# Will this change to a Trainium2 kernel pass its check?

The kernel runs 3 model parts in a row (eva02, sana, gemma270) on the 8 cores of one Trainium2 chip. It is written with Tile and Bass and kept as a source tree under src/, which a build step joins into one file. The check builds it, runs it in the instruction-level simulator with the race detector on, and compares the outputs with a reference. The source before the change passes.

## The change

~~~diff
--- a/src/common/env.py
+++ b/src/common/env.py
@@ -17,7 +17,7 @@
         self.rows = RowBias(tc, arena, "rows", "rows", 0, 2496, [
             ("e_b_down", 0, 0, e("b_down")), ("s_b_mdown", 0, 1344, s("b_mdown")), ("e_b_up", 32, 0, e("b_up")), ("s_b_v", 32, 1344, s("b_v")),
             ("e_b_o", 64, 0, e("b_o")), ("s_b_o", 64, 1344, s("b_o")), ("e_b_gate", 96, 0, e("b_gate")), ("s_b_k", 96, 1344, s("b_k"))])
-        self.expanded = None
+        self.expanded = self.h2 = self.normed = None
         self.sems, self.norms = {}, {n: scratch(arena, n, 4160 + 256 * i) for i, n in enumerate(NORMS)}
     def sem(self, name):
         if name not in self.sems:
--- a/src/eva02/attention.py
+++ b/src/eva02/attention.py
@@ -12,28 +12,30 @@
     pr.finish((K, 1))
     pr.turn((Q, 0))
     env.stream.pump(s, 14, after=(s.pe, pr.last))
-    pr.matmuls((V, 0), range(6))
+    pr.matmuls((V, 0), range(2))
     pr.turn((K, 1))
-    pr.finish((V, 0), range(6, 8))
-    pr.matmuls((Q, 1), range(4))
-    for u in ((K, 0), (K, 1), (Q, 0)):
+    pr.matmuls((V, 0), range(2, 5))
+    for u in ((K, 0), (Q, 0)):
         s.pe.wait(*pr.turned[u])
     mx.unit(0, 0, 0, [pr.read[K, 1]])
-    mx.unit(0, 1, 1, [pr.read[V, 0], pr.read[Q, 0]])
+    pr.finish((V, 0), range(5, 8))
+    mx.unit(1, 0, 1, [pr.read[V, 0], pr.read[Q, 0]])
+    pr.matmuls((Q, 1), range(4))
+    mx.unit(2, 0, 0)
     pr.finish((Q, 1), range(4, 8))
-    mx.unit(1, 0, 0)
-    pr.matmuls((V, 1), range(4))
+    mx.unit(3, 0, 1)
+    pr.matmuls((V, 1), range(3))
     pr.turn((Q, 1), on_pool=True)
-    mx.unit(1, 1, 1)
-    pr.finish((V, 1), range(4, 8))
+    s.pe.wait(*pr.turned[K, 1])
+    mx.unit(0, 1, 0)
+    pr.finish((V, 1), range(3, 8))
     env.stream.give(s, pr.load, pr.last)
     cache.load_values(env, s, t, s.pe, pr.last)
-    mx.unit(2, 0, 0)
+    mx.unit(1, 1, 1)
     pr.values(0, 6, pr.free[6])
-    mx.unit(2, 1, 1)
+    mx.unit(2, 1, 0)
     pr.values(1, 4, [pr.read[V, 1], pr.read[Q, 1]])
     s.pe.wait(*pr.free[7][0])
-    mx.unit(3, 0, 0)
     warm(7, 3)
     mx.unit(3, 1, 1)
     warm(7, 8)
@@ -57,7 +59,7 @@
     warm(7, 2)
     mix.divide(0, 2, end, on_act=False)
     end = mix.chunk(1, 3, rows, between=lambda r: warm(7, 3) if r == 1 else None)
-    warm(0, 8)
+    warm(0, 12)
     for i in range(2):
         s.hold_all([mix.s_read[i][0], (s.pe, s.pe.n)], env.arena.pairs[i])
     mix.divide(1, 3, end, on_act=True)
--- a/src/eva02/gate.py
+++ b/src/eva02/gate.py
@@ -1,11 +1,14 @@
 from src.common.ops import FN, MULT
 ORDER = (((0, 0), 2), ((0, 1), 3), ((1, 0), 0), ((1, 1), 1), ((0, 2), 2), ((1, 2), 3))
-def run(env, s, t):
+def products(env, s, t, loads, first, last):
     nc, ar, c = env.nc, env.arena, env.consts
-    a = s.act.sig(nc.scalar.copy(t["x2"][:], ar.pairs[0][:, :]))
-    s.hold(s.act, a, t["x2"])
-    loads, silu, hid, read, last = {}, {}, {}, {0: [(s.act, a)]}, {}
-    for n, ((tile, j), pair) in enumerate(ORDER):
+    silu, hid, read = {}, {}, {}
+    if first == 0:
+        s.act.wait(*env.normed)
+        a = s.act.sig(nc.scalar.copy(t["x2"][:], ar.pairs[0][:, :]))
+        s.hold(s.act, a, t["x2"], ar.pairs[0])
+    for n in range(first, last):
+        (tile, j), pair = ORDER[n]
         src, banks, done = t[("h2T", "h2T_par")[tile]], (2 * pair, 2 * pair + 1), []
         if j not in loads:
             loads[j] = [env.stream.take(s) for _ in range(2)]
@@ -15,13 +18,15 @@
             env.rows.open(c.ones, ar.bank(banks[i])[:, 0:448], ("e_b_gate", "e_b_up")[i], slice(j * 448, j * 448 + 448))
         for i in range(2):
             for k in range(8):
+                if first == 0:
+                    s.pe.wait(*env.h2[k])
                 v = nc.tensor.matmul(ar.bank(banks[i])[:, 0:448], src[:, k, :], loads[j][i][1][:, k, :], start=False, stop=k == 7)
             done.append(s.pe.sig(v))
             if tile:
                 env.stream.give(s, loads[j][i][0], done[i])
         out = t["hid"][:, tile, j * 448:j * 448 + 448]
         s.act.wait(s.pe, done[0])
-        if n > 2:
+        if n - 3 in hid:
             s.act.wait(s.dve, hid[n - 3])
         silu[n] = s.act.sig(nc.scalar.activation(out=t["silu"][:, n % 3], in_=ar.bank(banks[0])[:, 0:448], func=FN.Silu))
         s.dve.wait(s.pe, done[1])
@@ -29,11 +34,12 @@
         hid[n] = s.dve.sig(nc.vector.tensor_tensor(out=out, in0=ar.bank(banks[1])[:, 0:448], in1=t["silu"][:, n % 3], op=MULT))
         s.dve.wait(s.dve, hid[n])
         stat = s.dve.sig(nc.vector.bn_stats(out=t["stat"][:, tile, 6 * j:6 * j + 6], in_=out))
-        read[pair] = last[pair] = [(s.act, silu[n]), (s.dve, hid[n])]
-    for pair, readers in last.items():
-        for r in readers:
-            s.hold(*r, ar.pairs[pair])
-    s.hold(s.dve, stat, t["stat"], t["hid"])
-    nc.scalar.preload_act_table_set("abs_reciprocal_sqrt_and_small")
-    s.uses(t["h2T"], t["h2T_par"], t["silu"], c.half, env.rows.tile)
+        read[pair] = [(s.act, silu[n]), (s.dve, hid[n])]
+    for pair, readers in read.items():
+        s.hold_all(readers, ar.pairs[pair])
+    s.hold(s.dve, stat, t["stat"], t["hid"], t["silu"])
+def rest(env, s, t, loads):
+    products(env, s, t, loads, 2, 6)
+    env.nc.scalar.preload_act_table_set("abs_reciprocal_sqrt_and_small")
+    s.uses(t["h2T"], t["h2T_par"], env.consts.half, env.rows.tile)
 
--- a/src/eva02/hidden.py
+++ b/src/eva02/hidden.py
@@ -31,7 +31,7 @@
 def down_partner(env, s, t):
     nc, ar = env.nc, env.arena
     m, ready = scalars(env, s, t)
-    spin(nc, s, ar, 6, env.consts.ident, t["h2T"][:].rearrange("p a b -> p (a b)")[:, 0:512], 14, [])
+    spin(nc, s, ar, 6, env.consts.ident, t["h2T"][:].rearrange("p a b -> p (a b)")[:, 0:512], 7, [])
     par = turned(env, s, t, 1, m[1], ready[1], [4, 5], [], (s.act, s.dve))
     par.pair(0)
     par.pair(1)
--- a/src/eva02/layer.py
+++ b/src/eva02/layer.py
@@ -11,11 +11,11 @@
     ex.swap("mix", t["own"][:], t["mix"][:])
     env.stream.settle()
     with section("e_out") as s:
-        mlp_in.run(env, s, t)
+        loads = mlp_in.run(env, s, t)
     ex.to_partner("h_mlp", t["h2T_par"][:], t["h2T"][:])
     env.stream.settle()
     with section("e_gate") as s:
-        gate.run(env, s, t)
+        gate.rest(env, s, t, loads)
     ex.to_partner("stats", t["stat_par"][:], t["stat"][:])
     env.stream.settle()
     with section("e_down") as s:
--- a/src/eva02/mlp_in.py
+++ b/src/eva02/mlp_in.py
@@ -1,6 +1,7 @@
 from src.common.norm import RowNorm
 from src.common.turn import Turner
 from src.common.warm import spin
+from src.eva02.gate import products
 def open_residual(env, s, t):
     nc, ar, c = env.nc, env.arena, env.consts
     env.rows.wait(s)
@@ -36,10 +37,13 @@
     got = Turner(nc, s, ar, env.consts.ident, tiles, [2, 3, 6, 7], lanes=(s.act, s.dve)).all()
     for i, x in enumerate(got[1::2]):
         s.hold(*x, t["h2T"], ar.pairs[(1, 1, 3, 3)[i]])
-    s.hold(*q[3], pair)
+    env.h2, env.normed = got, q[3]
     nc.scalar.preload_act_table_set("silu_and_others")
 def run(env, s, t):
     open_residual(env, s, t)
     second_norm(env, s, t, out_projection(env, s, t))
+    loads = {}
+    products(env, s, t, loads, 0, 2)
     s.uses(t["own"], t["x_own"], t["xh_m"], env.consts.half, env.vec_a.cols, env.rows.tile)
+    return loads
 
--- a/src/eva02/own_norm.py
+++ b/src/eva02/own_norm.py
@@ -1,6 +1,6 @@
 import concourse.bass as bass
 from src.common.norm import RowNorm
-from src.common.ops import ADD
+from src.common.ops import ADD, MULT
 from src.common.warm import spin
 def loads(env, s, t, g):
     nc, c = env.nc, env.consts
@@ -56,11 +56,9 @@
     turn(1)
     statistics(3)
     env.vec_n.transpose(s, c.ident, ready, 7)
-    gains(env, s, t, 0, 2)
     turn(2)
-    gains(env, s, t, 2, 4)
     turn(3)
-    gains(env, s, t, 4, 8)
+    gains(env, s, t)
     done = biases(env, s, t)
     table(env, s, t, 0)
     table(env, s, t, 1)
@@ -80,12 +78,12 @@
     s.dve.wait(s.pe, p)
     s.uses(t["bias16"], env.stream.slot(0))
     return s.dve.sig(nc.vector.tensor_tensor(out=t["bias"][:], in0=ar.bank(6)[:, 0:3], in1=v.cols[:, 16:19], op=ADD))
-def gains(env, s, t, k0, k1):
+def gains(env, s, t):
     nc, v, w = env.nc, env.vec_n, env.stream.peek(0)
-    s.act.wait_dma(*env.stream.landed(0))
-    s.act.wait(s.dve, v.ready)
-    for k in range(k0, k1):
-        s.act.sig(nc.scalar.mul(t["w_gain"][:, :, k, :], w[:, :, k, :], v.cols[:, k:k + 1]))
+    s.dve.wait_dma(*env.stream.landed(0))
+    s.dve.wait(s.dve, v.ready)
+    for k in range(8):
+        s.dve.sig(nc.vector.tensor_scalar(out=t["w_gain"][:, :, k, :], in0=w[:, :, k, :], scalar1=v.cols[:, k:k + 1], scalar2=None, op0=MULT))
 def expand(env, s, t):
     nc = env.nc
     s.pool.wait_dma(env.sem("angles"), 64)
--- a/src/sana/layer.py
+++ b/src/sana/layer.py
@@ -11,9 +11,16 @@
     mx = attend.mix(env, s, t, q, bd)
     norm = mlp.out_projection(env, s, t, mx)
     free = cache.turn_keys(env, s, t, 3, [0, 1, 2])
-    mlp.second_norm(env, s, t, norm, free)
+    h2 = mlp.second_norm(env, s, t, norm, free)
+    mlp.keep_residual(env, s, t)
+    env.nc.scalar.preload_act_table_set("gelu_apprx_tanh_and_others")
+    up = []
+    own = mlp.up(env, s, t, 0, t["h2T_s"], up, (0, 1, 2), [], False, h2)
+    s.hold(*own[7], env.arena.pairs[0])
+    s.hold(*own[11], env.arena.pairs[1], t["hidT_s"])
     s.uses(*(t[n] for n in ("xh_s", "hT_s", "every", "qT", "bd", "mix_s", "mixT", "rden", "y")))
     s.uses(env.consts.half, env.vec_b.cols, env.rows.tile)
+    return up
 def enter_section(env, t, ex, loads):
     with env.lanes.section("s_enter") as s:
         enter.run(env, s, t, hidden.down_own(env, s, t, loads))
@@ -21,27 +28,25 @@
     env.stream.settle()
 def attention_section(env, t, ex):
     with env.lanes.section("s_attention") as s:
-        attention(env, s, t)
+        up = attention(env, s, t)
     ex.to_partner("h2_s", t["h2T_s_par"][:], t["h2T_s"][:])
     env.stream.settle()
-def mlp_sections(env, t, ex):
+    return up
+def mlp_sections(env, t, ex, up):
     section, nc = env.lanes.section, env.nc
     with section("s_up") as s:
-        nc.scalar.preload_act_table_set("gelu_apprx_tanh_and_others")
-        up, down, x3 = [], [], mlp.keep_residual(env, s, t)
-        own = mlp.up(env, s, t, 0, t["h2T_s"], up, (0, 1, 2), [], False)
-        par = mlp.up(env, s, t, 1, t["h2T_s_par"], up, (3, 4, 5), [x3[2]], True)
-        done = mlp.down(env, s, t, 1, down, (6, 7, 0), par, False, [own[3]])
+        down = []
+        par = mlp.up(env, s, t, 1, t["h2T_s_par"], up, (4, 5, 6), [], True)
+        done = mlp.down(env, s, t, 1, down, (7, 0, 1), par, False, [])
         for n in range(3):
             cols, lane = slice(n * 384, n * 384 + 384), (s.dve, s.act, s.dve)[n]
             lane.wait(s.pe, done[n])
-            src = env.arena.bank((6, 7, 0)[n])[:, 0:384]
+            src = env.arena.bank((7, 0, 1)[n])[:, 0:384]
             v = lane.sig(nc.scalar.copy(t["part_s"][:, cols], src) if lane is s.act else nc.vector.tensor_copy(t["part_s"][:, cols], src))
             s.hold(lane, v, t["part_s"], env.arena.pairs[3], env.arena.pairs[0])
         nc.scalar.preload_act_table_set("abs_reciprocal_sqrt_and_small")
-        s.hold(*own[11], env.arena.pairs[1], env.arena.pairs[0])
-        s.hold(*par[11], env.arena.pairs[1], env.arena.pairs[2], t["hidT_s"])
-        s.uses(t["h2T_s"], t["h2T_s_par"], env.vec_b.cols)
+        s.hold(*par[11], env.arena.pairs[2], env.arena.pairs[3], t["hidT_s"])
+        s.uses(t["h2T_s_par"], env.vec_b.cols)
     ex.to_partner("part_s", t["part_s_in"][:], t["part_s"][:])
     env.stream.settle()
     with section("s_down") as s:
--- a/src/sana/mlp.py
+++ b/src/sana/mlp.py
@@ -22,20 +22,23 @@
     q = [norm.apply(xh[:, n * 384:n * 384 + 384], ar.bank(5 + n)[:, 0:384]) for n in range(3)]
     tiles = [(xh[:, k * 128:k * 128 + 128], q[k // 3], v("s_g_m", k), v("s_b_m", k), t["h2T_s"][:, k, :]) for k in range(9)]
     got = Turner(nc, s, ar, env.consts.ident, tiles, [3, 4, 0, 1, 2], free, lanes=(s.act, s.dve)).all()
-    s.hold(*q[2], ar.pairs[2], ar.pairs[3])
     for i, bank in enumerate((3, 4, 0, 1, 2)):
         s.hold(*got[min(2 * i + 1, 8)], ar.pairs[bank // 2], t["h2T_s"])
+    s.act.wait(*q[2])
+    return got
 def keep_residual(env, s, t):
     out = []
     for n in range(3):
         out.append((s.act, s.act.sig(env.nc.scalar.copy(t["x3"][:, n * 384:n * 384 + 384], env.arena.bank(5 + n)[:, 0:384]))))
-    s.hold(*out[2], t["x3"])
+    s.hold(*out[2], t["x3"], env.arena.pairs[2], env.arena.pairs[3])
     return out
-def up(env, s, t, tile, src, loads, banks, free, give):
+def up(env, s, t, tile, src, loads, banks, free, give, ready=()):
     nc, ar, v, got, width = env.nc, env.arena, env.vec_b, [], lambda m: 128 if m < 11 else 32
     for w in free:
         s.pe.wait(*w)
     for k in range(9):
+        for x in ready[k:k + 1]:
+            s.pe.wait(*x)
         if k % 2 == 0 and len(loads) < 5:
             loads.append(env.stream.take(s))
         w = loads[k // 2][1][:, k % 2]
--- a/src/schedule.py
+++ b/src/schedule.py
@@ -33,9 +33,9 @@
         ex = exchange.Exchange(env.tc, cc)
         sana_layer.enter_section(env, t, ex, eva02_layer.run(env, t, ex))
         y0.send(ex)
-        sana_layer.attention_section(env, t, ex)
+        up = sana_layer.attention_section(env, t, ex)
         y0.store(ex)
-        sana_layer.mlp_sections(env, t, ex)
+        sana_layer.mlp_sections(env, t, ex, up)
         y1.send(ex)
         y1.store(ex)
         gemma_layer.attention_section(env, t, ex)
~~~

## Review

The diff moves mlp.up for tile 0 into the s_attention section and hands it the list from mlp.second_norm as ready, indexed by k. What does the changed area of src/sana/mlp.py do with banks, waits and the nine k steps, and what order does Turner's result get used in?

~~~text
$ cat -n src/sana/mlp.py | sed -n '1,75p'
1	from src.common.norm import RowNorm
2	from src.common.ops import ADD, FN
3	from src.common.turn import Turner
4	from src.common.warm import spin
5	def out_projection(env, s, t, mx):
6	    nc, ar = env.nc, env.arena
7	    norm = RowNorm(env, s, "s_m", 1e-5)
8	    loads = [env.stream.take(s) for _ in range(3)]
9	    for n in range(3):
10	        for k in range(9):
11	            s.pe.wait(*mx[k])
12	            v = nc.tensor.matmul(ar.bank(5 + n)[:, 0:384], t["mixT"][:, k, :], loads[k // 3][1][:, k % 3, n * 384:n * 384 + 384], start=False, stop=k == 8)
13	        p = s.pe.sig(v)
14	        norm.chunk(ar.bank(5 + n)[:, 0:384], (s.pe, p))
15	    for n, _ in loads:
16	        env.stream.give(s, n, p)
17	    norm.finish()
18	    spin(nc, s, ar, 0, env.consts.ident, t["mixT"][:].rearrange("p a b -> p (a b)")[:, 0:512], 4, [])
19	    return norm
20	def second_norm(env, s, t, norm, free):
21	    nc, ar, xh, v = env.nc, env.arena, t["xh_s"], env.vec_b
22	    q = [norm.apply(xh[:, n * 384:n * 384 + 384], ar.bank(5 + n)[:, 0:384]) for n in range(3)]
23	    tiles = [(xh[:, k * 128:k * 128 + 128], q[k // 3], v("s_g_m", k), v("s_b_m", k), t["h2T_s"][:, k, :]) for k in range(9)]
24	    got = Turner(nc, s, ar, env.consts.ident, tiles, [3, 4, 0, 1, 2], free, lanes=(s.act, s.dve)).all()
25	    s.hold(*q[2], ar.pairs[2], ar.pairs[3])
26	    for i, bank in enumerate((3, 4, 0, 1, 2)):
27	        s.hold(*got[min(2 * i + 1, 8)], ar.pairs[bank // 2], t["h2T_s"])
28	def keep_residual(env, s, t):
29	    out = []
30	    for n in range(3):
31	        out.append((s.act, s.act.sig(env.nc.scalar.copy(t["x3"][:, n * 384:n * 384 + 384], env.arena.bank(5 + n)[:, 0:384]))))
32	    s.hold(*out[2], t["x3"])
33	    return out
34	def up(env, s, t, tile, src, loads, banks, free, give):
35	    nc, ar, v, got, width = env.nc, env.arena, env.vec_b, [], lambda m: 128 if m < 11 else 32
36	    for w in free:
37	        s.pe.wait(*w)
38	    for k in range(9):
39	        if k % 2 == 0 and len(loads) < 5:
40	            loads.append(env.stream.take(s))
41	        w = loads[k // 2][1][:, k % 2]
42	        for m in list(range(8)) + ([11, 8, 9, 10] if k == 8 else [8, 9, 10, 11]):
43	            p = width(m)
44	            ps = ar.bank(banks[m // 4])[0:p, m % 4 * 128:m % 4 * 128 + 128]
45	            x = nc.tensor.matmul(ps, w[:, m * 128:m * 128 + p], src[:, k, :], start=k == 0 and m % 4 == 0, stop=k == 8 and m in (3, 7, 10))
46	        n = s.pe.sig(x)
47	        if give and (k % 2 or k == 8):
48	            env.stream.give(s, loads[k // 2][0], n)
49	    s.act.wait(s.pe, n)
50	    for m in range(12):
51	        p = width(m)
52	        ps = ar.bank(banks[m // 4])[0:p, m % 4 * 128:m % 4 * 128 + 128]
53	        a = s.act.sig(nc.scalar.activation(out=t["hidT_s"][0:p, tile, m, :], in_=ps, func=FN.Gelu_apprx_tanh, bias=v("s_b_mup", m)[0:p], scale=1.0))
54	        got.append((s.act, a))
55	    return got
56	def down(env, s, t, tile, loads, banks, hid, bias, free):
57	    nc, ar, done = env.nc, env.arena, {}
58	    for w in free:
59	        s.pe.wait(*w)
60	    for n in range(3):
61	        if bias:
62	            env.rows.open(env.consts.ones, ar.bank(banks[n])[:, 0:384], "s_b_mdown", slice(n * 384, n * 384 + 384))
63	    for k in range(12):
64	        if k % 3 == 0 and len(loads) < 4:
65	            loads.append(env.stream.take(s))
66	        if hid:
67	            s.pe.wait(*hid[k])
68	        p = 128 if k < 11 else 32
69	        for n in range(3):
70	            x = nc.tensor.matmul(ar.bank(banks[n])[:, 0:384], t["hidT_s"][0:p, tile, k, :], loads[k // 3][1][0:p, k % 3, n * 384:n * 384 + 384], start=not bias and k == 0, stop=k == 11)
71	            if k == 11:
72	                done[n] = s.pe.sig(x)
73	    return done
~~~

In src/sana/mlp.py, step k=0 of up (lines 38 to 45) would start all three of its banks, 0, 1 and 2 for the moved call, with, of the ready list, just ready[0] waited for; line 24 gives Turner the banks 3, 4, 0, 1, 2. Where is Turner defined, and which other places use it?

~~~text
$ grep -rnE Turner src
src/sana/mlp.py:3:from src.common.turn import Turner
src/sana/mlp.py:24:    got = Turner(nc, s, ar, env.consts.ident, tiles, [3, 4, 0, 1, 2], free, lanes=(s.act, s.dve)).all()
src/sana/enter.py:3:from src.common.turn import Turner
src/sana/enter.py:25:    return Turner(nc, s, ar, env.consts.ident, tiles, [6, 7, 3], before, lanes=(s.act, s.dve)).all()
src/sana/attend.py:2:from src.common.turn import Turner
src/sana/attend.py:76:    return Turner(nc, s, ar, env.consts.ident, tiles, [3, 4], bd, lanes=(s.act, s.dve)).all()
src/common/turn.py:2:class Turner:
src/eva02/hidden.py:2:from src.common.turn import Turner
src/eva02/hidden.py:27:    return Turner(nc, s, env.arena, env.consts.ident, tiles, banks, free, lanes)
src/eva02/mlp_in.py:2:from src.common.turn import Turner
src/eva02/mlp_in.py:36:    got = Turner(nc, s, ar, env.consts.ident, tiles, [2, 3, 6, 7], lanes=(s.act, s.dve)).all()
~~~

The grep showed class Turner at src/common/turn.py line 2. Which tiles share a bank there, which engine copies each tile out, what does got hold per entry, and does PE itself wait for the copies of banks 0, 1 and 2 before up could start them?

~~~text
$ cat -n src/common/turn.py | sed -n '1,40p'
1	from src.common.ops import ADD, FN, MULT
2	class Turner:
3	    def __init__(self, nc, s, arena, ident, tiles, banks, free=(), lanes=None):
4	        self.nc, self.s, self.arena, self.ident, self.tiles, self.banks = nc, s, arena, ident, tiles, banks
5	        self.got, self.readers, self.free, self.lanes = [], {}, free, lanes or (s.dve, s.act)
6	    def pair(self, i):
7	        nc, s, bank = self.nc, self.s, self.banks[i % len(self.banks)]
8	        for w in self.readers.get(bank, self.free):
9	            s.pe.wait(*w)
10	        part = self.tiles[2 * i:2 * i + 2]
11	        for j, (src, ready, *_) in enumerate(part):
12	            s.pe.wait(*ready)
13	            p = src.shape[-1]
14	            v = nc.tensor.transpose(self.arena.bank16(bank)[0:p, j * 128:j * 128 + 128], src, self.ident)
15	        n = s.pe.sig(v)
16	        lane = self.lanes[i % len(self.lanes)]
17	        lane.wait(s.pe, n)
18	        for j, (src, ready, g, b, dst) in enumerate(part):
19	            ps = self.arena.bank16(bank)[0:src.shape[-1], j * 128:j * 128 + 128]
20	            if lane is s.act:
21	                v = nc.scalar.activation(out=dst, in_=ps, func=FN.Identity, scale=g, bias=b) if g is not None else nc.scalar.copy(dst, ps)
22	            elif g is not None:
23	                v = nc.vector.tensor_scalar(out=dst, in0=ps, scalar1=g, scalar2=b, op0=MULT, op1=ADD)
24	            else:
25	                v = nc.vector.tensor_copy(dst, ps)
26	            self.got.append((lane, lane.sig(v)))
27	        self.readers[bank] = [self.got[-1]]
28	    def all(self):
29	        for i in range(-(-len(self.tiles) // 2)):
30	            self.pair(i)
31	        return self.got
~~~

turn.py lines 6 to 27: PE waits for a bank's copies just when that bank comes round again; of nine tiles, 4 and 5 lie in bank 0, 6 and 7 in bank 1, 8 in bank 2. Open hazards: up's k=0 overwrites those banks before got[4] to got[8]; hidT_s, x3, x2, hid and silu may share bytes; stream order; bank views. Where are these tiles and views set?

~~~text
$ grep -rnE '"?(hidT_s|x3|hid|silu|w_gain|x2)"|def bank|def pair|self\.pairs|def scratch' src
src/main.py:11:    spec |= {n: (PAIR,) for n in ("eva02_b_gate", "eva02_b_up", "eva02_g_hid", "eva02_b_hid", "sana_b_mup")}
src/sana/layer.py:43:        s.hold(*par[11], env.arena.pairs[1], env.arena.pairs[2], t["hidT_s"])
src/sana/layer.py:51:        x = s.dve.sig(nc.vector.tensor_tensor(out=t["x3"][:], in0=t["x3"][:], in1=t["part_s_in"][:], op=ADD))
src/sana/layer.py:57:            y.append((s.dve, s.dve.sig(nc.vector.tensor_tensor(out=t["y1"][:, cols], in0=t["x3"][:, cols], in1=env.arena.bank(2 + n)[:, 0:384], op=ADD))))
src/sana/layer.py:60:        s.uses(t["x3"], t["part_s_in"], t["hidT_s"], env.rows.tile, env.consts.half, *env.arena.pairs[1:4])
src/sana/mlp.py:31:        out.append((s.act, s.act.sig(env.nc.scalar.copy(t["x3"][:, n * 384:n * 384 + 384], env.arena.bank(5 + n)[:, 0:384]))))
src/sana/mlp.py:32:    s.hold(*out[2], t["x3"])
src/sana/mlp.py:53:        a = s.act.sig(nc.scalar.activation(out=t["hidT_s"][0:p, tile, m, :], in_=ps, func=FN.Gelu_apprx_tanh, bias=v("s_b_mup", m)[0:p], scale=1.0))
src/sana/mlp.py:70:            x = nc.tensor.matmul(ar.bank(banks[n])[:, 0:384], t["hidT_s"][0:p, tile, k, :], loads[k // 3][1][0:p, k % 3, n * 384:n * 384 + 384], start=not bias and k == 0, stop=k == 11)
src/sana/plan.py:13:    "x3": ([128, 1152], F32, "work", 26752),
src/sana/plan.py:14:    "hidT_s": ([128, 2, 12, 128], BF16, "work", 31360),
src/sana/enter.py:79:    s.uses(*(t[n] for n in ("xh_s", "kk", "vv", "bd", "part_in", "x2")), env.vec_b.cols, env.consts.half)
src/common/turn.py:6:    def pair(self, i):
src/common/norm.py:2:def scratch(arena, name, at):
src/common/arena.py:13:        self.pairs = [ctx.enter_context(nc.psum_tensor(f"pair{i}", [128, 1024], F32)) for i in range(4)]
src/common/arena.py:23:    def bank(self, i):
src/common/arena.py:24:        return self.pairs[i // 2][:, i % 2 * 512:i % 2 * 512 + 512]
src/common/arena.py:25:    def bank16(self, i):
src/common/env.py:14:        self.vec_a = Vectors(tc, arena, "vec_a", 1856, [("e_" + n, e(n)) for n in ("g_m", "b_m", "g_hid", "b_hid")]
src/common/exchange.py:4:NAMES = ("h0", "h1", "h2", "h3", "mix", "h_mlp", "stats", "part", "states", "h2_s", "part_s", "tokens", "x2", "parts", "y0", "y1")
src/gemma270/layer.py:16:    ex.gather("x2", t["x2_all"][:], t["x2_g"][:].rearrange("p k b -> p (k b)"))
src/eva02/project.py:11:        self.w = t["w_gain"]
src/eva02/gate.py:5:    a = s.act.sig(nc.scalar.copy(t["x2"][:], ar.pairs[0][:, :]))
src/eva02/gate.py:6:    s.hold(s.act, a, t["x2"])
src/eva02/gate.py:22:        out = t["hid"][:, tile, j * 448:j * 448 + 448]
src/eva02/gate.py:26:        silu[n] = s.act.sig(nc.scalar.activation(out=t["silu"][:, n % 3], in_=ar.bank(banks[0])[:, 0:448], func=FN.Silu))
src/eva02/gate.py:29:        hid[n] = s.dve.sig(nc.vector.tensor_tensor(out=out, in0=ar.bank(banks[1])[:, 0:448], in1=t["silu"][:, n % 3], op=MULT))
src/eva02/gate.py:36:    s.hold(s.dve, stat, t["stat"], t["hid"])
src/eva02/gate.py:38:    s.uses(t["h2T"], t["h2T_par"], t["silu"], c.half, env.rows.tile)
src/eva02/plan.py:9:    "w_gain": ([128, 3, 8, 128], BF16, "work", 23552),
src/eva02/plan.py:18:    "x2": ([128, 1024], F32, "work", 0),
src/eva02/plan.py:20:    "silu": ([128, 3, 448], BF16, "work", 6144),
src/eva02/plan.py:21:    "hid": ([128, 2, 1344], BF16, "work", 8832),
src/eva02/attention.py:64:    names = ("a0", "a1", "a2", "a3", "b0", "b1", "b2", "b3", "w_gain", "bias", "raw", "trig", "turn_a", "turn_b", "qk", "val", "probs", "m_row", "max_part", "max_neg", "max_t", "recip", "mix")
src/eva02/hidden.py:18:    nc, v, hid, h = env.nc, env.vec_a, t["hid"][:, tile], []
src/eva02/hidden.py:26:        tiles.append((hid[:, k * 128:k * 128 + w], h[k], v("e_g_hid", k)[0:w], v("e_b_hid", k)[0:w], t["hidT"][0:w, tile, k, :]))
src/eva02/hidden.py:62:    s.hold(s.pe, last[1], t["hid"], t["h2T"])
src/eva02/hidden.py:79:    return s.dve.sig(env.nc.vector.tensor_tensor(out=t["x2"][:], in0=t["x2"][:], in1=t["part_in"][:], op=ADD))
src/eva02/hidden.py:84:    return s.dve.sig(env.nc.vector.tensor_tensor(out=t["y"][:, c5], in0=t["x2"][:, c5], in1=env.arena.bank(2 + ch), op=ADD))
src/eva02/own_norm.py:69:    s.uses(t["x4"], t["xh"], t["x_own"], t["w_gain"], t["bias"], env.rows.tile, t["angles"], t["expand"], t["trig"], ar.pairs[3], ar.pairs[2])
(41 lines in all)
~~~

The grep put x3 at work offset 26752 and hidT_s at 31360 in src/sana/plan.py, and arena.py lines 23 to 25 make bank i half of pair i//2. Since the change writes x3 and hidT_s inside s_attention, does another tile of that section, such as y, xh_s, qT, mixT or h2T_s, lie on those bytes?

~~~text
$ cat -n src/sana/plan.py | sed -n '1,60p'
1	from src.common.ops import BF16, F32
2	PLAN = {
3	    "xh_s": ([128, 1152], BF16, "work", 0),
4	    "state": ([128, 297], BF16, "work", 2304),
5	    "rden": ([128, 3, 12], F32, "work", 2912),
6	    "hT_s": ([128, 9, 128], BF16, "work", 4096),
7	    "kk": ([128, 1152], BF16, "work", 6400),
8	    "vv": ([128, 36, 33], BF16, "work", 8704),
9	    "mix_s": ([128, 1152], BF16, "work", 11104),
10	    "mixT": ([128, 9, 128], BF16, "work", 13408),
11	    "bd": ([128, 9, 132], BF16, "work", 15712),
12	    "qT": ([128, 9, 128], BF16, "work", 22144),
13	    "x3": ([128, 1152], F32, "work", 26752),
14	    "hidT_s": ([128, 2, 12, 128], BF16, "work", 31360),
15	    "h2T_s": ([128, 9, 128], BF16, "work", 37888),
16	    "part_s": ([128, 1152], BF16, "work", 11104),
17	    "y1": ([128, 1152], BF16, "work", 22144),
18	    "every": ([128, 8, 297], BF16, "land", 6336),
19	    "h2T_s_par": ([128, 9, 128], BF16, "land", 11104),
20	    "part_s_in": ([128, 1152], BF16, "land", 13408),
21	}
~~~

The earlier grep put x2 at work offset 0, silu at 6144 and hid at 8832 in src/eva02/plan.py. Since the change writes them inside e_out, does own, x_own, xh_m or another tile of that section lie on those bytes?

~~~text
$ cat -n src/eva02/plan.py | sed -n '1,40p'
1	from src.common.ops import BF16, F32
2	PLAN = {
3	    "trig": ([128, 2, 1024], BF16, "work", 0),
4	    "expand": ([128, 2, 1024], BF16, "work", 4096),
5	    "angles": ([128, 2, 8, 32], BF16, "work", 8192),
6	    "raw": ([128, 3, 1024], BF16, "work", 9216),
7	    "x4": ([128, 4, 1024], BF16, "work", 15360),
8	    "xh": ([128, 2, 1024], BF16, "work", 9216),
9	    "w_gain": ([128, 3, 8, 128], BF16, "work", 23552),
10	    "turn_a": ([128, 2, 512], F32, "work", 15360),
11	    "turn_b": ([128, 2, 512], F32, "work", 19456),
12	    "probs": ([128, 6, 2, 512], BF16, "work", 23552),
13	    "recip": ([128, 512], F32, "work", 35840),
14	    "x_own": ([128, 1024], BF16, "work", 39936),
15	    "xh_m": ([128, 1024], BF16, "work", 37888),
16	    "bias": ([128, 3], F32, "work", 44032),
17	    "bias16": ([128, 8], BF16, "work", 44064),
18	    "x2": ([128, 1024], F32, "work", 0),
19	    "h2T": ([128, 8, 128], BF16, "work", 4096),
20	    "silu": ([128, 3, 448], BF16, "work", 6144),
21	    "hid": ([128, 2, 1344], BF16, "work", 8832),
22	    "hidT": ([128, 2, 11, 128], BF16, "work", 14208),
23	    "y": ([128, 1152], BF16, "work", 19840),
24	    "part_out": ([128, 1024], BF16, "work", 37888),
25	    "stat": ([128, 2, 18], F32, "work", 24192),
26	    "stat_all": ([128, 2, 2, 18], F32, "work", 24352),
27	    "own": ([128, 8, 128], BF16, "land", 0),
28	    "h2T_par": ([128, 8, 128], BF16, "land", 2048),
29	    "part_in": ([128, 1024], BF16, "land", 4096),
30	    "stat_par": ([128, 2, 18], F32, "land", 6144),
31	    "val": ([128, 8, 128], BF16, "cache", 18432),
32	    "qk": ([128, 2, 1024], BF16, "cache", 20480),
33	    "m_row": ([128, 1024], BF16, "cache", 24576),
34	    "mix": ([128, 8, 128], BF16, "cache", 26624),
35	    "max_part": ([128, 8, 2, 2], F32, "cache", 28672),
36	    "max_neg": ([128, 2, 8], BF16, "cache", 28800),
37	    "max_t": ([128, 4, 2], F32, "cache", 28864),
38	}
39	PLAN |= {f"{h}{i}": ([128, 8, 128], BF16, "cache", 8192 * n + 2048 * i) for n, h in enumerate("ab") for i in range(4)}
~~~

x3 fills 26752 to 31360 and hidT_s 31360 to 37504, x2 0 to 4096, silu 6144 to 8832, hid 8832 to 14208; in work no tile of those sections printed so far meets them. The bank 0 hazard stands. Where are take, give, settle, hold, section and wait set, so a hidden PE wait could be found?

~~~text
$ grep -rnE 'def (take|give|settle|hold|hold_all|section|wait|wait_dma|sig|uses|landed|pump)\b' src
src/common/rowbias.py:12:    def wait(self, s):
src/common/stream.py:32:    def pump(self, s, upto=None, after=None):
src/common/stream.py:52:    def landed(self, n):
src/common/stream.py:54:    def take(self, s):
src/common/stream.py:60:    def give(self, s, n, count):
src/common/stream.py:64:    def settle(self):
src/common/lanes.py:5:    def sig(self, inst):
src/common/lanes.py:9:    def wait(self, other, n):
src/common/lanes.py:13:    def wait_dma(self, sem, n):
src/common/lanes.py:21:    def hold(self, lane, n, *tensors):
src/common/lanes.py:23:    def hold_all(self, waits, *tensors):
src/common/lanes.py:26:    def uses(self, *tensors):
src/common/lanes.py:42:    def section(self, name):
~~~

The grep pointed to src/common/lanes.py lines 5 to 42 for wait, sig, hold and section, and to stream.py line 54 for take. Does lane.wait stop the engine for just the count named, is hold only an end-of-section release or a wait in the section, and is there an implicit order between PE and ACT?

~~~text
$ cat -n src/common/lanes.py | sed -n '1,75p'
1	from contextlib import contextmanager
2	class Lane:
3	    def __init__(self, eng, sem):
4	        self.eng, self.sem, self.n, self.seen = eng, sem, 0, {}
5	    def sig(self, inst):
6	        inst.then_inc(self.sem, 1)
7	        self.n += 1
8	        return self.n
9	    def wait(self, other, n):
10	        if n > self.seen.get(id(other), 0):
11	            self.seen[id(other)] = n
12	            self.eng.wait_ge(other.sem, n)
13	    def wait_dma(self, sem, n):
14	        self.eng.wait_ge(sem, n)
15	class Section:
16	    def __init__(self, nc, sems):
17	        self.pe, self.act, self.dve, self.pool = (
18	            Lane(e, s) for e, s in zip((nc.tensor, nc.scalar, nc.vector, nc.gpsimd), sems)
19	        )
20	        self.done, self.all, self.late, self.norm_read = {}, [], [], {}
21	    def hold(self, lane, n, *tensors):
22	        self.done.setdefault((lane.sem, n), []).extend(t[:] for t in tensors)
23	    def hold_all(self, waits, *tensors):
24	        for w in waits:
25	            self.hold(*w, *tensors)
26	    def uses(self, *tensors):
27	        self.all.extend(tensors)
28	    def close(self):
29	        for tensor, given in self.late:
30	            if not given():
31	                self.hold(self.pe, self.pe.n, tensor)
32	        lanes = [x for x in (self.pe, self.act, self.dve, self.pool) if x.n]
33	        for x in lanes:
34	            self.hold(x, x.n, *self.all)
35	        return self.done
36	class Lanes:
37	    def __init__(self, tc):
38	        self.tc = tc
39	        self.sets = [[tc.alloc_semaphore(f"{e}{i}") for e in ("pe", "act", "dve", "pool")] for i in range(2)]
40	        self.turn = 0
41	    @contextmanager
42	    def section(self, name):
43	        s = Section(self.tc.nc, self.sets[self.turn])
44	        self.turn ^= 1
45	        done = {}
46	        with self.tc.tile_critical(name=name, done=done):
47	            yield s
48	            done.update(s.close())
~~~

lanes.py lines 9 to 14: a wait covers just the named count, and hold (21 to 22) records tensors under a lane's count, handed over when the section closes, without adding a wait. Still open are the stream slots: both layers now take loads in one section and give them in the next. Do take, give and settle in stream.py, found at lines 54 to 64, permit that, and does take add any PE wait?

~~~text
$ cat -n src/common/stream.py | sed -n '1,80p'
1	from src.common.arena import BF16, SLOTS, SLOT
2	class Load:
3	    def __init__(self, shape, parts):
4	        self.shape, self.parts = shape, parts
5	class Stream:
6	    def __init__(self, tc, arena):
7	        self.nc, self.arena = tc.nc, arena
8	        self.filled = [tc.alloc_semaphore(f"filled{i}") for i in range(SLOTS)]
9	        self.level = [0] * SLOTS
10	        self.slots = [arena.place(f"slot{i}", [128, SLOT // 2], BF16, "ring", i * SLOT) for i in range(SLOTS)]
11	        self.fences = {}
12	        self.loads, self.issued, self.taken, self.credit, self.target = [], 0, 0, {}, {}
13	    def add(self, loads):
14	        self.loads += loads
15	    def fence(self, name):
16	        self.fences[name] = len(self.loads)
17	    def lift(self, name, s, lane, count):
18	        del self.fences[name]
19	        self.pump(s, after=(lane, count))
20	    def slot(self, n):
21	        return self.slots[n % SLOTS]
22	    def view(self, n):
23	        shape = self.loads[n].shape
24	        size = 1
25	        for d in shape:
26	            size *= d
27	        flat = self.slot(n)[:, 0:size]
28	        if len(shape) == 1:
29	            return flat
30	        names = " ".join("abc"[:len(shape)])
31	        return flat.rearrange(f"p ({names}) -> p {names}", **dict(zip("abc", shape)))
32	    def pump(self, s, upto=None, after=None):
33	        if after:
34	            self.nc.sync.wait_ge(after[0].sem, after[1])
35	        while self.issued < min([upto or len(self.loads), len(self.loads), *self.fences.values()]):
36	            n = self.issued
37	            if n >= SLOTS:
38	                if n - SLOTS not in self.credit:
39	                    return
40	                lane, count = self.credit[n - SLOTS]
41	                if lane is not None:
42	                    self.nc.sync.wait_ge(lane.sem, count)
43	            view = self.view(n)
44	            for pick, src in self.loads[n].parts:
45	                self.nc.sync.dma_start(out=pick(view), in_=src).then_inc(self.filled[n % SLOTS], 16)
46	                self.level[n % SLOTS] += 16
47	            self.target[n] = self.level[n % SLOTS]
48	            s.hold(s.pe, max(s.pe.n, 1), self.slot(n))
49	            self.issued += 1
50	    def peek(self, n):
51	        return self.view(n)
52	    def landed(self, n):
53	        return self.filled[n % SLOTS], self.target[n]
54	    def take(self, s):
55	        n = self.taken
56	        self.taken += 1
57	        s.pe.wait_dma(self.filled[n % SLOTS], self.target[n])
58	        s.late.append((self.slot(n), lambda: n in self.credit))
59	        return n, self.view(n)
60	    def give(self, s, n, count):
61	        self.credit[n] = (s.pe, count)
62	        s.hold(s.pe, count, self.slot(n))
63	        self.pump(s)
64	    def settle(self):
65	        self.credit = {n: (None, 0) for n in self.credit}
66	def by_rows(src, k0, k1, pick=lambda v: v, cols=None, step=1):
67	    src = src[:, :] if cols is None else src[:, cols]
68	    out = []
69	    for k in range(k0, k1, step):
70	        n = min(step, k1 - k)
71	        part = src[k * 128:(k + n) * 128, :].rearrange("(k p) c -> p k c", k=n)
72	        out.append((lambda v, a=k - k0, b=k - k0 + n: pick(v)[:, a:b], part))
73	    return out
~~~

stream.py lines 54 to 59: take adds a DMA wait on PE for the slot alone, and a slot not given is held at section close, so carried loads are permitted. Nothing printed makes PE wait for got[4] to got[8] before step k=0 of up; the changed up waits for them at steps 4 to 8. Whether such an overwrite is reported turns on the simulator: where does lib handle races in PSUM?

~~~text
$ grep -rnE '[Rr]ace.?([Dd]etect|[Cc]ondition)|data race|race_detect' lib/concourse
(library or docs, not printed)
~~~

The grep pointed to lib/concourse/race_detector.pyi for the detector and to bass.py line 1412, where the parameter detect_race_conditions defaults to True. Does the detector judge accesses by happens-before clocks, so that an overwrite with no semaphore path from the reader is raised whatever the simulated times are?

~~~text
$ cat -n lib/concourse/race_detector.pyi | sed -n '36,115p'
(library or docs, not printed)
~~~

race_detector.pyi lines 44 to 49: unordered access to one PSUM bank by two engines in one quadrant is a reported conflict, even without byte overlap. One comparable move is open, in e_out, where gate.products starts banks 4 to 7 (ORDER pairs 2 and 3). Who else uses banks 4 to 7 in mlp_in.py, and is each waited for first?

~~~text
$ cat -n src/eva02/mlp_in.py | sed -n '1,49p'
1	from src.common.norm import RowNorm
2	from src.common.turn import Turner
3	from src.common.warm import spin
4	def open_residual(env, s, t):
5	    nc, ar, c = env.nc, env.arena, env.consts
6	    env.rows.wait(s)
7	    s.pe.wait_dma(env.sem("x_own"), 16)
8	    env.vec_a.transpose(s, c.ident, 0, 7)
9	    env.vec_b.transpose(s, c.ident, 0, 6)
10	    for ch in range(2):
11	        c5 = slice(ch * 512, ch * 512 + 512)
12	        env.rows.open(c.ones, ar.bank(ch), "e_b_o", c5)
13	        nc.tensor.matmul(ar.bank(ch), c.ident, t["x_own"][:, c5], start=False, stop=False)
14	    spin(nc, s, ar, 2, c.ident, t["x_own"][:, 0:512], 6, [])
15	def out_projection(env, s, t):
16	    nc, ar = env.nc, env.arena
17	    norm = RowNorm(env, s, "e_m", 1e-6)
18	    loads = [env.stream.take(s) for _ in range(3)]
19	    for ch in range(2):
20	        c5 = slice(ch * 512, ch * 512 + 512)
21	        for k in range(8):
22	            v = nc.tensor.matmul(ar.bank(ch), t["own"][:, k, :], loads[k // 3][1][:, k % 3, c5], start=False, stop=k == 7)
23	        p = s.pe.sig(v)
24	        norm.chunk(ar.bank(ch), (s.pe, p))
25	    for n, _ in loads:
26	        env.stream.give(s, n, p)
27	    norm.finish()
28	    spin(nc, s, ar, 2, env.consts.ident, t["own"][:].rearrange("p a b -> p (a b)")[:, 0:512], 8, [])
29	    return norm
30	def second_norm(env, s, t, norm):
31	    s.act.wait(s.dve, env.vec_a.ready)
32	    s.dve.wait(s.dve, env.vec_a.ready)
33	    nc, ar, xh, v, pair = env.nc, env.arena, t["xh_m"], env.vec_a, env.arena.pairs[0]
34	    q = [norm.apply(xh[:, i * 256:i * 256 + 256], pair[:, i * 256:i * 256 + 256]) for i in range(4)]
35	    tiles = [(xh[:, k * 128:k * 128 + 128], q[k // 2], v("e_g_m", k), v("e_b_m", k), t["h2T"][:, k, :]) for k in range(8)]
36	    got = Turner(nc, s, ar, env.consts.ident, tiles, [2, 3, 6, 7], lanes=(s.act, s.dve)).all()
37	    for i, x in enumerate(got[1::2]):
38	        s.hold(*x, t["h2T"], ar.pairs[(1, 1, 3, 3)[i]])
39	    s.hold(*q[3], pair)
40	    nc.scalar.preload_act_table_set("silu_and_others")
41	def run(env, s, t):
42	    open_residual(env, s, t)
43	    second_norm(env, s, t, out_projection(env, s, t))
44	    s.uses(t["own"], t["x_own"], t["xh_m"], env.consts.half, env.vec_a.cols, env.rows.tile)
~~~

mlp_in.py line 36 gives Turner banks 2, 3, 6 and 7 in e_out; the n=0 loop of gate.products waits for env.h2[0] to [7] before n=1 opens pair 3, so pair 3 is closed there. Open: the mx.unit order, w_gain on DVE, the changed spin and warm counts. Does the check report the unordered overwrite of PSUM banks 0, 1 and 2 in s_attention?

## Verdict

1. The change moves mlp.up for tile 0 from s_up into s_attention, after second_norm, keep_residual and a preload, and hands it Turner's list got as ready.
2. Before, the section boundary ordered the two: mlp.py lines 26 to 27 held the banks until got, and up ran in the next section. Now, of Turner's copies, up makes PE wait for ready[k] alone, at step k.
3. By turn.py lines 6 to 27 and mlp.py line 24, tiles 4 and 5 lie in bank 0 (ACT copies), 6 and 7 in bank 1 (DVE), 8 in bank 2 (ACT). PE waits for a bank's copies just when Turner reuses the bank; banks 0, 1 and 2 are not reused.
4. Step k=0 of up (mlp.py lines 42 to 45) writes all three banks after ready[0], an ACT copy from bank 3. That count precedes got[4] on ACT and orders no DVE copy. take adds a DMA wait (stream.py line 57), hold no wait (lanes.py lines 21 to 22). PE's overwrite is thus unordered with the reads of got[4] to got[8]. race_detector.pyi lines 44 to 49 name this conflict.
5. Closed: x3, hidT_s, x2, silu and hid against the two plans; carried stream loads (stream.py lines 54 to 64); pair 3 in e_out.
6. Open: attention's mx.unit order, w_gain on DVE, spins. Step 4 weighs most: data race.

Forecast: data race.

## The check

~~~text
tile_stack_eva02_sana_gemma270.py: 42 modules, 1753 lines
E   concourse.bass_interp.WorkerRaceCondition: Worker process crashed during simulation: 1 (exit code 1), 2 (exit code 1), 3 (exit code 1), 4 (exit code 1), 5 (exit code 1), 6 (exit code 1), 7 (exit code 1), 8 (exit code 1)
E   Worker 1 raised bass_rust.PsumBankConflict: PSUM bank conflict (core 0): Activation READ(pair0) and the earlier PE WRITE(pair0) both use PSUM bank 0, partitions 0-31, and nothing orders them: the earlier instruction is PE instruction #1062 and engine Activation is only synchronized with PE instructions through #1055. Two engines may not access one 2048-byte PSUM bank within the same 32-partition quadrant at the same time, reads included and whether or not their bytes overlap (here partitions 0-127 on PE and 0-127 on Activation): the bank is one single-ported RAM per partition and the hardware does not arbitrate. On trn2 the NEFF runs to completion and NRT reports TRAINIUM_NC_ERROR_TYPE_PSUM_COLLISION (NRT_EXEC_COMPLETED_WITH_ERR, code 1004), a colliding read can return corrupted data and a colliding Activation or DVE write is mostly dropped; measured for every pairing of a PE write, an Activation read or write and a DVE read or write in one block, clean across quadrants and across banks. Order the two with a semaphore wait, or put them on different banks. (neuron-cc's scheduler f
E   Prior Instruction I-6348 :  PE Matmult out=[dt.float32@pair0_set+384:[[1024, 128], [1, 128]]] in=[dt.bfloat16@timed_kernel/h2T_s_194_set:[[1152, 128], [1, 128]], dt.bfloat16@timed_kernel/slot2_96_set+384:[[3584, 128], [1, 128]]] start_tensor_calc=False stop_tensor_calc=False tile_size=(128, 128) tile_position=(0, 0)  layer=timed_kernel
E   Current Instruction I-6327 : ACT Activation wait:S[pe0]>=76 out=[dt.bfloat16@timed_kernel/h2T_s_194_set+512:[[1152, 128], [1, 128]]] in=[dt.bfloat16@pair0_set:[[2048, 128], [1, 128]], dt.float32@timed_kernel/vec_b_cols_116_set+31:[[128, 128], [1, 1]], dt.float32@timed_kernel/vec_b_cols_116_set+22:[[128, 128], [1, 1]], 0] func=ActivationFunctionType.Identity  update:S[act0]++1 layer=timed_kernel
E   Prior WRITE AP: PhysicalAccessPattern(ap=[[1024, 128], [1, 128]], offset=384, dtype=dt.float32, dynamic_ap_info=None, memref='pair0', memsetref='pair0_set', shape_register=None, bass_ap=None)
E   Current READ AP: PhysicalAccessPattern(ap=[[2048, 128], [1, 128]], offset=0, dtype=dt.bfloat16, dynamic_ap_info=None, memref='pair0', memsetref='pair0_set', shape_register=None, bass_ap=None)
E   Prior Instruction Traceback:
E     File "test_sim_stack_eva02_sana_gemma270.py", line 1161, in test_tile_stack_eva02_sana_gemma270
E       _rtest()
E     File "test_sim_stack_eva02_sana_gemma270.py", line 867, in test_tile_stack_eva02_sana_gemma270
E       _ret = tile_stack_eva02_sana_gemma270_kernel(tc, ins, outs)
E     File "src/main.py:17, in tile_stack_eva02_sana_gemma270_kernel
E       schedule__run(common_env__Env(tc, common_arena__Arena(tc.nc, ctx), ins), outs)
E     File "src/schedule.py:36, in schedule__run
E       up = sana_layer__attention_section(env, t, ex)
E     File "src/sana/layer.py:31, in sana_layer__attention_section
E       up = sana_layer__attention(env, s, t)
E     File "src/sana/layer.py:18, in sana_layer__attention
E       own = sana_mlp__up(env, s, t, 0, t["h2T_s"], up, (0, 1, 2), [], False, h2)
E     File "src/sana/mlp.py:48, in sana_mlp__up
E       x = nc.tensor.matmul(ps, w[:, m * 128:m * 128 + p], src[:, k, :], start=k == 0 and m % 4 == 0, stop=k == 8 and m in (3, 7, 10))
E   Current Instruction Traceback:
E     File "test_sim_stack_eva02_sana_gemma270.py", line 1161, in test_tile_stack_eva02_sana_gemma270
E       _rtest()
E     File "test_sim_stack_eva02_sana_gemma270.py", line 867, in test_tile_stack_eva02_sana_gemma270
E       _ret = tile_stack_eva02_sana_gemma270_kernel(tc, ins, outs)
E     File "src/main.py:17, in tile_stack_eva02_sana_gemma270_kernel
E       schedule__run(common_env__Env(tc, common_arena__Arena(tc.nc, ctx), ins), outs)
E     File "src/schedule.py:36, in schedule__run
E       up = sana_layer__attention_section(env, t, ex)
E     File "src/sana/layer.py:31, in sana_layer__attention_section
E       up = sana_layer__attention(env, s, t)
E     File "src/sana/layer.py:14, in sana_layer__attention
E       h2 = sana_mlp__second_norm(env, s, t, norm, free)
E     File "src/sana/mlp.py:24, in sana_mlp__second_norm
E       got = common_turn__Turner(nc, s, ar, env.consts.ident, tiles, [3, 4, 0, 1, 2], free, lanes=(s.act, s.dve)).all()
E     File "src/common/turn.py:30, in all
E       self.pair(i)
E     File "src/common/turn.py:21, in pair
E       v = nc.scalar.activation(out=dst, in_=ps, func=common_ops__FN.Identity, scale=g, bias=b) if g is not None else nc.scalar.copy(dst, ps)
E   (The other workers' errors are in this exception's `raised`, and on stderr.)
1 failed
~~~

## Finding the cause

The check confirmed it: ACT's copy at turn.py line 21 reads pair0 bank 0 with PE's matmul at mlp.py line 48 unordered against it, on core 0. Does check.log give the conflict of any worker other than worker 1?

~~~text
$ grep -rnE 'Worker [0-9]+ raised|bank conflict|Race|uninitialized' check.log
509:E   concourse.bass_interp.WorkerRaceCondition: Worker process crashed during simulation: 1 (exit code 1), 2 (exit code 1), 3 (exit code 1), 4 (exit code 1), 5 (exit code 1), 6 (exit code 1), 7 (exit code 1), 8 (exit code 1)
510:E   Worker 1 raised bass_rust.PsumBankConflict: PSUM bank conflict (core 0): Activation READ(pair0) and the earlier PE WRITE(pair0) both use PSUM bank 0, partitions 0-31, and nothing orders them: the earlier instruction is PE instruction #1062 and engine Activation is only synchronized with PE instructions through
~~~

All eight workers crashed; the lines found give the conflict of worker 1 alone: PE writes pair0 bank 0 ahead of ACT's read. The diff's own layer change is where up gets its free list. What are the current lines of src/sana/layer.py around turn_keys, second_norm, up and the holds, and which banks do the neighbouring calls take?

~~~text
$ cat -n src/sana/layer.py | sed -n '1,65p'
1	from src.common.ops import ADD
2	from src.eva02 import hidden
3	from src.gemma270 import cache, hand
4	from src.sana import attend, enter, mlp
5	def attention(env, s, t):
6	    q = attend.query(env, s, t)
7	    attend.open_residual(env, s, t)
8	    free = cache.turn_keys(env, s, t, 2, [3, 4], lanes=(s.act, s.dve))
9	    bd = attend.gather_states(env, s, t, free)
10	    env.stream.lift("states", s, s.pe, s.pe.n)
11	    mx = attend.mix(env, s, t, q, bd)
12	    norm = mlp.out_projection(env, s, t, mx)
13	    free = cache.turn_keys(env, s, t, 3, [0, 1, 2])
14	    h2 = mlp.second_norm(env, s, t, norm, free)
15	    mlp.keep_residual(env, s, t)
16	    env.nc.scalar.preload_act_table_set("gelu_apprx_tanh_and_others")
17	    up = []
18	    own = mlp.up(env, s, t, 0, t["h2T_s"], up, (0, 1, 2), [], False, h2)
19	    s.hold(*own[7], env.arena.pairs[0])
20	    s.hold(*own[11], env.arena.pairs[1], t["hidT_s"])
21	    s.uses(*(t[n] for n in ("xh_s", "hT_s", "every", "qT", "bd", "mix_s", "mixT", "rden", "y")))
22	    s.uses(env.consts.half, env.vec_b.cols, env.rows.tile)
23	    return up
24	def enter_section(env, t, ex, loads):
25	    with env.lanes.section("s_enter") as s:
26	        enter.run(env, s, t, hidden.down_own(env, s, t, loads))
27	    ex.gather("states", t["every"][:], t["state"][:], block=True)
28	    env.stream.settle()
29	def attention_section(env, t, ex):
30	    with env.lanes.section("s_attention") as s:
31	        up = attention(env, s, t)
32	    ex.to_partner("h2_s", t["h2T_s_par"][:], t["h2T_s"][:])
33	    env.stream.settle()
34	    return up
35	def mlp_sections(env, t, ex, up):
36	    section, nc = env.lanes.section, env.nc
37	    with section("s_up") as s:
38	        down = []
39	        par = mlp.up(env, s, t, 1, t["h2T_s_par"], up, (4, 5, 6), [], True)
40	        done = mlp.down(env, s, t, 1, down, (7, 0, 1), par, False, [])
41	        for n in range(3):
42	            cols, lane = slice(n * 384, n * 384 + 384), (s.dve, s.act, s.dve)[n]
43	            lane.wait(s.pe, done[n])
44	            src = env.arena.bank((7, 0, 1)[n])[:, 0:384]
45	            v = lane.sig(nc.scalar.copy(t["part_s"][:, cols], src) if lane is s.act else nc.vector.tensor_copy(t["part_s"][:, cols], src))
46	            s.hold(lane, v, t["part_s"], env.arena.pairs[3], env.arena.pairs[0])
47	        nc.scalar.preload_act_table_set("abs_reciprocal_sqrt_and_small")
48	        s.hold(*par[11], env.arena.pairs[2], env.arena.pairs[3], t["hidT_s"])
49	        s.uses(t["h2T_s_par"], env.vec_b.cols)
50	    ex.to_partner("part_s", t["part_s_in"][:], t["part_s"][:])
51	    env.stream.settle()
52	    with section("s_down") as s:
53	        done = mlp.down(env, s, t, 0, down, (2, 3, 4), None, True, [])
54	        for n, _ in down:
55	            env.stream.give(s, n, done[2])
56	        x = s.dve.sig(nc.vector.tensor_tensor(out=t["x3"][:], in0=t["x3"][:], in1=t["part_s_in"][:], op=ADD))
57	        y = []
58	        s.dve.wait(s.dve, x)
59	        for n in range(3):
60	            cols = slice(n * 384, n * 384 + 384)
61	            s.dve.wait(s.pe, done[n])
62	            y.append((s.dve, s.dve.sig(nc.vector.tensor_tensor(out=t["y1"][:, cols], in0=t["x3"][:, cols], in1=env.arena.bank(2 + n)[:, 0:384], op=ADD))))
63	        s.hold(*y[2], t["y1"])
64	        hand.turn_last_rows(env, s, t, y[0:2], 6, [])
65	        s.uses(t["x3"], t["part_s_in"], t["hidT_s"], env.rows.tile, env.consts.half, *env.arena.pairs[1:4])
~~~

layer.py line 18 passes an empty free list, and line 13 returns free from cache.turn_keys on banks 0, 1 and 2. Turner's first use of each bank waits for that list, so the order of its five banks may be changed. What does turn_keys return, and does that cover the last reader of each of its banks?

~~~text
$ grep -rnE 'def turn_keys|return|Turner|readers|free|banks' src/gemma270/cache.py
8:def turn_keys(env, s, t, i, banks, free=(), lanes=None):
15:            z, bank, lane = min(a + 4, t1), banks[n % len(banks)], lanes[n % len(lanes)]
16:            for x in read.get(bank, free):
27:    return [x for r in read.values() for x in r]
~~~

The grep of cache.py shows turn_keys returning the kept readers over all its banks (line 27), and turn.py line 8 makes PE wait for that list at Turner's first pair, so Turner may begin with banks 0, 1 and 2. Does the check pass once up waits for those three banks' last copies and still takes the last three tiles step by step?

The message names a PSUM bank conflict on pair0 bank 0: PE's matmul at src/sana/mlp.py line 48 against ACT's copy at src/common/turn.py line 21. Turner (mlp.py line 24) puts tiles 4 and 5 in bank 0, 6 and 7 in bank 1, 8 in bank 2. The change calls up in the same section with banks (0, 1, 2), an empty free list and h2 as ready (layer.py line 18). Step k=0 writes all three banks but, of Turner's copies, waits for h2[0] alone, a copy out of bank 3, so PE can overtake the copies behind h2[4] to h2[8]. The patch turns banks 0, 1 and 2 first and makes up wait for their last copies, h2[1], h2[3] and h2[5]; tiles 6 to 8, in banks 3 and 4, stay waited for per step.

~~~diff
--- a/src/sana/layer.py
+++ b/src/sana/layer.py
@@ -15,7 +15,7 @@
     mlp.keep_residual(env, s, t)
     env.nc.scalar.preload_act_table_set("gelu_apprx_tanh_and_others")
     up = []
-    own = mlp.up(env, s, t, 0, t["h2T_s"], up, (0, 1, 2), [], False, h2)
+    own = mlp.up(env, s, t, 0, t["h2T_s"], up, (0, 1, 2), [h2[1], h2[3], h2[5]], False, h2)
     s.hold(*own[7], env.arena.pairs[0])
     s.hold(*own[11], env.arena.pairs[1], t["hidT_s"])
     s.uses(*(t[n] for n in ("xh_s", "hT_s", "every", "qT", "bd", "mix_s", "mixT", "rden", "y")))
--- a/src/sana/mlp.py
+++ b/src/sana/mlp.py
@@ -21,8 +21,8 @@
     nc, ar, xh, v = env.nc, env.arena, t["xh_s"], env.vec_b
     q = [norm.apply(xh[:, n * 384:n * 384 + 384], ar.bank(5 + n)[:, 0:384]) for n in range(3)]
     tiles = [(xh[:, k * 128:k * 128 + 128], q[k // 3], v("s_g_m", k), v("s_b_m", k), t["h2T_s"][:, k, :]) for k in range(9)]
-    got = Turner(nc, s, ar, env.consts.ident, tiles, [3, 4, 0, 1, 2], free, lanes=(s.act, s.dve)).all()
-    for i, bank in enumerate((3, 4, 0, 1, 2)):
+    got = Turner(nc, s, ar, env.consts.ident, tiles, [0, 1, 2, 3, 4], free, lanes=(s.act, s.dve)).all()
+    for i, bank in enumerate((0, 1, 2, 3, 4)):
         s.hold(*got[min(2 * i + 1, 8)], ar.pairs[bank // 2], t["h2T_s"])
     s.act.wait(*q[2])
     return got
~~~

The conflict on pair0 should disappear, since PE waits for h2[1], h2[3] and h2[5] before it writes banks 0, 1 and 2, while tiles 6 to 8 are copied from banks 3 and 4. The check likely passes; a later hazard in s_up or beyond, not yet reached by the run, remains possible.

~~~text
tile_stack_eva02_sana_gemma270.py: 42 modules, 1753 lines
Relative error of output 0 in the simulator: 4.780e-03
Relative error of output 1 in the simulator: 4.270e-03
Relative error of output 2 in the simulator: 5.753e-03
1 passed
~~~

The fix was run again with one part left out at a time (lines of the changed kernel):
- src/sana/layer.py:18: needed; without it: E   concourse.bass_interp.WorkerRaceCondition: Worker process crashed during simulation: 1 (exit code 1), 2 (exit code 1), 3 (exit code 1), 4 (exit code 1), 5 (exit code 1), 6 (exit code 1), 7 (exit c
- src/sana/mlp.py:24: needed; without it: E   concourse.bass_interp.WorkerRaceCondition: Worker process crashed during simulation: 1 (exit code 1), 2 (exit code 1), 3 (exit code 1), 4 (exit code 1), 5 (exit code 1), 6 (exit code 1), 7 (exit c

## Why

The change calls mlp.up for tile 0 in s_attention, after second_norm, on PSUM banks 0, 1 and 2. Turner had put tiles 4 to 8 in those banks. Step k=0 of up writes all three banks but, of Turner's copies, waited only for h2[0], out of bank 3. Worker 1 raised PsumBankConflict on pair0 bank 0, between PE's matmul (src/sana/mlp.py:48) and ACT's copy (src/common/turn.py:21). The passing version turns into banks 0 to 4 in order and has PE wait for h2[1], h2[3] and h2[5] before step k=0; leaving out either part brought WorkerRaceCondition back, in messages cut before any bank is named. Up's first writes failed in the changed kernel, where some Turner copies from its banks were not ordered before them, and held when a section boundary or explicit waits ordered them all.

Read before the verdict: src/sana/mlp.py:1-75, src/common/turn.py:1-40, src/sana/plan.py:1-60, src/eva02/plan.py:1-40, src/common/lanes.py:1-75, src/common/stream.py:1-80, lib/concourse/race_detector.pyi:36-115, src/eva02/mlp_in.py:1-49.
